# Will this change to a Trainium2 kernel pass its check?

The kernel runs 3 model parts in a row (ast, sdxl, stablelm) on the 8 cores of one Trainium2 chip. It is written with Tile and Bass and kept as a source tree under src/, which a build step joins into one file. The check builds it, runs it in the instruction-level simulator with the race detector on, and compares the outputs with a reference. The source before the change passes.

## The change

~~~diff
--- a/src/ast/attention.py
+++ b/src/ast/attention.py
@@ -17,7 +17,7 @@
     bias, banks = p.wide_of("b_o", i), k.arena.banks[4:6]
     seeds = [seed(k, bank, bias[:, at : at + n], (0, p.x[:, at : at + n])) for (_, _, at, n), bank in zip(PIECES, banks)]
     k.stream.ahead = 4
-    k.stream.window((19, 22)[i], (k.pe, k.pe.at))
+    k.stream.window((13, 15)[i], (k.pe, k.pe.at))
     filler()
     project(k, p, f"ast{i}_o", p.mix_in, PIECES, banks, seeds, HEADS.phases(p.got), meanwhile)
 
--- a/src/ast/layer.py
+++ b/src/ast/layer.py
@@ -18,7 +18,6 @@
         warm(5)
         p.early.turn(k.arena.banks[0])
     def first_steps():
-        p.ones = ones_row(k, p.K, slice(0, HEADS.units), cleared)
         p.x_mark = k.dve, k.dve.tick(nc.vector.tensor_copy(p.x[:, :WIDTH], p.x_in[:]))
     def clear_rest():
         rest = slice(HEADS.units, 5)
@@ -27,7 +26,9 @@
     for i in range(LAYERS):
         x = p.x_in if i == 0 else p.x
         if i == 0:
+            p.zeros = 0
             qkv(k, p, i, x, in_norm, dict(pair_a=first_steps, die_a=lambda: p.cols.turn(k.arena.banks[7])))
+            p.ones = ones_row(k, p.K, slice(0, HEADS.units), cleared)
         else:
             qkv(k, p, i, x, warm, dict(pair_a=lambda: memory.turn(k, sdxl)))
             tally, mark = k.exchange.left("die_b")
--- a/src/ast/mlp.py
+++ b/src/ast/mlp.py
@@ -21,7 +21,7 @@
         windows={},
     )
     share(k, p, norm, p.x, filler)
-    k.stream.window((21, 29)[i], (k.dve, k.dve.at), (k.act, k.act.at))
+    k.stream.window((27, 29)[i], (k.dve, k.dve.at), (k.act, k.act.at))
     if after_share:
         after_share()
     hidden(k, p, c, between)
--- a/src/common/attend.py
+++ b/src/common/attend.py
@@ -22,7 +22,7 @@
             k.stream.window(windows[2], (k.pe, k.pe.at + 8))
         if last:
             p.got["past"] = ex.past()
-    ready = [(k.pool, p.ones), *p.k_marks]
+    ready = [(k.pool, p.zeros), *p.k_marks]
     for eng in (nc.scalar, nc.vector):
         for name in heads.arrivals():
             ex.sent(name).wait(eng, ex.sent(name).at)
@@ -30,7 +30,7 @@
     att.run(ready, p, after_unit, v_bias)
     for name in heads.arrivals():
         p.got[name] = ex.got(name)
-    p.ones = zero_row(k, p.Q)
+    p.zeros = zero_row(k, p.Q)
     if gelu:
         nc.scalar.preload_act_table(ACTF.Gelu_apprx_tanh)
 class Attention:
@@ -71,6 +71,7 @@
             else:
                 rest.step(name)
         scores(2)
+        self.k.pool.wait(self.k.nc.tensor, p.ones)
         self.block(0, 0, 0)
         self.row(0, 1)
         self.block(0, 0, 1)
--- a/src/schedule.py
+++ b/src/schedule.py
@@ -48,7 +48,7 @@
             q.load_angles(k, nc.sync)
         stages = [lambda: s.cols.turn(k.arena.banks[6]), *lm_plan.constants(k, q, *k.arena.banks[6:8])]
         ast.run(k, a, warm, constants, more_loads, stages, s)
-        sdxl.attention(k, s, a.y0, a.x_mark, a.ones, lambda: ast.gather(k, a, y0_all))
+        sdxl.attention(k, s, a.y0, a.x_mark, a.zeros, lambda: ast.gather(k, a, y0_all))
         sdxl.rest(k, s, a.y0, lambda: lm.clear(k, q), lm.in_mlp(k, q), lambda: lm.early_biases(k, q))
         lm.norm(k, q)
         sdxl.gather(k, s, y1_all)
--- a/src/sdxl/layer.py
+++ b/src/sdxl/layer.py
@@ -5,8 +5,8 @@
 from src.sdxl.cross_attention import cross
 from src.sdxl.mlp import mlp
 from src.sdxl.self_attention import out, qkv
-def attention(k, p, y0, x_mark, ones, gather):
-    p.x_mark, p.ones = x_mark, ones
+def attention(k, p, y0, x_mark, zeros, gather):
+    p.x_mark, p.zeros, p.ones = x_mark, zeros, 0
     qkv(k, p, y0)
     attend(k, p, HEADS, windows=(13, 26, 13), after_v=gather, gelu=False)
 def rest(k, p, y0, after_share, steps, meanwhile):
~~~

## Review

The change moves the ones row of layer 0, splits p.ones into p.zeros and p.ones, and alters stream windows. What do the lines of src/common/attend.py show about who waits for p.ones and where the rows are written?

~~~text
$ cat -n src/common/attend.py | sed -n '1,80p'
1	from src.common.dims import ACTF, ALU, AXIS, BF16, DIE, HEAD, P, SCALE, UNIT
2	from src.common.consts import zero_row
3	from src.common.heads import mix_plan
4	from src.common.tally import Slot
5	def attend(k, p, heads, windows, after_v=None, gelu=True, v_bias=None):
6	    ex, nc = k.exchange, k.nc
7	    att = Attention(k, heads, p)
8	    k.stream.ahead = 4
9	    k.stream.window(windows[0], *p.k_marks)
10	    def v_sent():
11	        k.stream.ahead = 6
12	        k.stream.window(windows[1], *p.v_marks)
13	        if after_v:
14	            after_v()
15	    def after_unit(u):
16	        ex.drain("k0", "k", "v")
17	        for tally in (k.act, k.dve):
18	            tally.wait(nc.gpsimd, tally.at)
19	        last = u == heads.units - 1
20	        ex.send(heads.arrival(u), mix_plan(heads, u, p.mixT, p.mix_in), distances=range(DIE))
21	        if u == 0:
22	            k.stream.window(windows[2], (k.pe, k.pe.at + 8))
23	        if last:
24	            p.got["past"] = ex.past()
25	    ready = [(k.pool, p.ones), *p.k_marks]
26	    for eng in (nc.scalar, nc.vector):
27	        for name in heads.arrivals():
28	            ex.sent(name).wait(eng, ex.sent(name).at)
29	    p.rest.on_sent = v_sent
30	    att.run(ready, p, after_unit, v_bias)
31	    for name in heads.arrivals():
32	        p.got[name] = ex.got(name)
33	    p.ones = zero_row(k, p.Q)
34	    if gelu:
35	        nc.scalar.preload_act_table(ACTF.Gelu_apprx_tanh)
36	class Attention:
37	    def __init__(self, k, heads, p):
38	        self.k, self.h = k, heads
39	        self.Q, self.K, self.V, self.mixT, self.PT, self.mixn = p.Q, p.K, p.V, p.mixT, p.PT, p.mixn
40	        b = k.arena.banks
41	        self.s_banks, self.t_banks, self.a_bank, self.r_bank = b[0:4], b[4:6], b[6], b[7]
42	        self.turn_bank = Slot(self.r_bank.ap[:HEAD])
43	        self.turn_bank.credits = list(self.r_bank.credits)
44	        self.nm2, self.nmb, self.recs = p.maxima
45	        self.maxima, self.rows, self.row_read, self.t_marks, self.norm_marks = {}, {}, {}, {}, {}
46	        self.scored = self.exps = 0
47	    def run(self, ready, p, after_unit, v_bias):
48	        self.p, self.far_k, self.after_unit, self.v_bias = p, (p.got["k0"], p.got["k"]), after_unit, v_bias
49	        self.q_marks, rest = p.q_marks, p.rest
50	        last = self.last = self.h.units - 1
51	        steps = [(u, tb, half) for u in range(1, last + 1) for tb in range(3) for half in range(2)]
52	        later = list(rest.s.later)
53	        def meanwhile():
54	            if later:
55	                for name in later.pop(0):
56	                    rest.step(name)
57	        def scores(n=1):
58	            for step in steps[:n]:
59	                self.score(*step)
60	            del steps[:n]
61	        for name in rest.s.start:
62	            if name in ("own", "far"):
63	                for tally, mark in ready:
64	                    tally.wait(self.k.nc.tensor, mark)
65	                for tb in range(3):
66	                    self.half(tb, int(name == "far"))
67	            elif name == "row":
68	                self.row(0, 0)
69	            elif name == "warm":
70	                self.k.warm(2, self.r_bank)
71	            else:
72	                rest.step(name)
73	        scores(2)
74	        self.block(0, 0, 0)
75	        self.row(0, 1)
76	        self.block(0, 0, 1)
77	        meanwhile()
78	        scores(2)
79	        self.block(0, 1, 0)
80	        self.row(0, 2)
~~~

attend.py line 25 puts the p.ones count into ready, and lines 62 to 66 wait for it on the tensor engine before the first score blocks; line 33 then stores the zero_row count in p.ones. Which tiles does Attention.half read further down the file?

~~~text
$ cat -n src/common/attend.py | sed -n '80,159p'
80	        self.row(0, 2)
81	        self.block(0, 1, 1)
82	        meanwhile()
83	        scores(2)
84	        self.block(0, 2, 0)
85	        meanwhile()
86	        self.block(0, 2, 1)
87	        scores(2)
88	        self.row(1)
89	        scores(2)
90	        for u in range(1, last):
91	            first = u == 1
92	            self.chunk(u, 0)
93	            scores()
94	            self.before_last(u - 1)
95	            self.chunk(u, 1)
96	            if not first:
97	                self.finish(u - 1)
98	            scores()
99	            self.chunk(u, 2)
100	            if first:
101	                self.block_values(0, 0, self.a_bank)
102	            scores()
103	            self.chunk(u, 3)
104	            if first:
105	                self.block_values(0, 1, self.a_bank)
106	            scores()
107	            self.chunk(u, 4)
108	            if first:
109	                self.finish(0)
110	            scores()
111	            if not first:
112	                self.values(u, 0)
113	                self.values(u, 1)
114	            self.row(u + 1)
115	            self.chunk(u, 5)
116	            if first:
117	                self.values(u, 0)
118	                self.values(u, 1)
119	            self.values(u, 2)
120	            self.turn(u - 1)
121	            self.values(u, 3)
122	            scores()
123	        keep_up = lambda: self.k.warm(1, self.s_banks[3], 2 * P)
124	        self.block(last, 0, 0)
125	        self.before_last(last - 1)
126	        self.block(last, 0, 1)
127	        self.finish(last - 1)
128	        self.block(last, 1, 0)
129	        keep_up()
130	        self.block_values(last, 0, self.s_banks[0])
131	        self.block(last, 1, 1)
132	        keep_up()
133	        self.turn(last - 1)
134	        self.block(last, 2, 0)
135	        keep_up()
136	        self.block_values(last, 1, self.s_banks[1])
137	        self.block(last, 2, 1)
138	        keep_up()
139	        self.block_values(last, 2, self.s_banks[2])
140	        p.almost = self.k.pe, self.k.pe.at
141	        self.k.warm(2, self.t_banks[0], 2 * P)
142	        self.block_turn((0, 1), self.turn_bank, False)
143	        self.block_turn((2,), self.s_banks[3], True)
144	        self.r_bank.credits += self.turn_bank.credits
145	    def query(self, u, tb):
146	        tally, mark = self.q_marks[u]
147	        tally.wait(self.k.nc.tensor, mark)
148	        return self.Q[:, u * UNIT + tb * P : u * UNIT + (tb + 1) * P]
149	    def half(self, tb, half):
150	        k, nc = self.k, self.k.nc
151	        bank = k.arena.banks[self.p.rest.s.half_banks[tb]]
152	        if half == 1:
153	            self.far_k[0][0].wait(nc.tensor, self.far_k[0][1])
154	        q = self.query(0, tb)
155	        bank.claim(nc.tensor)
156	        k.pe.wait(nc.vector, k.pe.tick(nc.tensor.matmul(bank.ap[:, :UNIT], lhsT=q, rhs=self.K[:, half, 0, :], start=True, stop=True)))
157	        k.dve.tick(nc.vector.tensor_reduce(self.nm2[:, 0, tb, half : half + 1], bank.ap[:, :UNIT], axis=AXIS.X, op=ALU.max, negate=True))
158	        bank.give(k.dve)
159	        if half == 1:
~~~

Lines 2 and 33 of attend.py name zero_row from src/common/consts.py, whose body is not printed. What do the row helpers in that file write, on which engine, and what count do they return?

~~~text
$ cat -n src/common/consts.py | sed -n '1,70p'
1	from src.common.dims import ALU, BF16, F32, HEAD, P, UNIT
2	def identity(k):
3	    nc, ident = k.nc, k.ident
4	    m = k.pool.tick(nc.gpsimd.memset(ident[:], 1.0))
5	    k.pool.wait(nc.gpsimd, m)
6	    k.pool.tick(
7	        nc.gpsimd.affine_select(
8	            out=ident[:], in_=ident[:], pattern=[[1, P]], compare_op=ALU.is_equal, fill=0.0, base=0, channel_multiplier=-1
9	        )
10	    )
11	    k.ident_mark = k.pool.at
12	class Columns:
13	    def __init__(self, k, name, offset, parts, rows_at):
14	        self.k, self.name, self.parts, self.first = k, f"{name}_cols", parts, {}
15	        total, self.layer_cols = 0, {}
16	        for key, src in parts:
17	            n = max(row + s.shape[0] for row, _, s in src) if isinstance(src, list) else src.shape[-1] // P
18	            self.first[key] = total
19	            self.layer_cols[key] = n // 2
20	            total += n
21	        assert total <= P
22	        self.total = total
23	        self.rows = k.arena.put(f"{name}_rows", [P, P], BF16, rows_at)
24	        self.cols = k.arena.put(f"{name}_cols", [P, total], F32, offset)
25	    def load(self, queue, keys=None):
26	        for key, src in self.parts:
27	            at = self.first[key]
28	            if keys is not None and key not in keys:
29	                continue
30	            if isinstance(src, list):
31	                for row, col, s in src:
32	                    n, m = s.shape
33	                    self.k.side(self.name, self.rows[at + row : at + row + n, col : col + m], s, queue)
34	            else:
35	                n = src.shape[-1] // P
36	                self.k.side(self.name, self.rows[at : at + n, :], src.rearrange("(n p) -> n p", p=P), queue)
37	    def turn(self, bank):
38	        k, nc = self.k, self.k.nc
39	        k.loaded(self.name, nc.tensor)
40	        k.pool.wait(nc.tensor, k.ident_mark)
41	        bank.claim(nc.tensor)
42	        out = bank.ap.bitcast(BF16)[:, : self.total]
43	        m = k.pe.tick(nc.tensor.transpose(out, self.rows[: self.total, :], k.ident[: self.total, : self.total]))
44	        k.pe.wait(nc.vector, m)
45	        m = k.dve.tick(nc.vector.tensor_copy(self.cols[:], out))
46	        bank.give(k.dve)
47	        for eng in (nc.vector, nc.scalar):
48	            k.dve.wait(eng, m)
49	    def by_layer(self, key, layer, n):
50	        at = self.first[key] + 2 * n + layer
51	        return self.cols[:, at : at + 1]
52	    def get(self, key, start=0, n=1):
53	        key, layer = key if key not in self.first else (key, 0)
54	        at = self.first[key] + layer * self.layer_cols[key] + start
55	        return self.cols[:, at : at + n]
56	def clear_qk(k, Q, K, V, units):
57	    nc = k.nc
58	    k.dve.tick(nc.vector.memset(V[:, 0, :, units, HEAD:], 1.0))
59	    k.dve.tick(nc.vector.memset(Q[64:P, units.start * UNIT : units.stop * UNIT], 0.0))
60	    k.dve.tick(nc.vector.memset(K[64:P, :, units], 0.0))
61	def ones_row(k, K, units, cleared):
62	    k.dve.wait(k.nc.gpsimd, cleared)
63	    k.pool.wait(k.nc.gpsimd, k.pool.at)
64	    return k.pool.tick(k.nc.gpsimd.memset(K[64:65, :, units], 1.0))
65	def zero_row(k, Q):
66	    nc = k.nc
67	    k.pe.wait(nc.gpsimd, k.pe.at)
68	    k.pool.wait(nc.gpsimd, k.pool.at)
69	    return k.pool.tick(nc.gpsimd.memset(Q[64:65], 0.0))
~~~

Columns.turn, ones_row and zero_row were shown: ones_row (lines 61 to 64) is a gpsimd memset of row 64 of K after the cleared count and the last pool count; zero_row clears row 64 of Q. Attention.half line 156 reads every partition of K in half. The possible hazards are half or score reading row 64 of K with no order to the moved memset; K sent before ones; Q row 64 unclean with zeros at 0; the moved windows blocking. What does ast/layer.py set around the row?

~~~text
$ cat -n src/ast/layer.py | sed -n '1,70p'
1	from src.ast.attention import out, qkv
2	from src.ast.config import HEADS, LAYERS, OWN_BLOCKS, WIDTH
3	from src.ast.mlp import mlp
4	from src.common.attend import attend
5	from src.common.consts import clear_qk, ones_row
6	from src.common.dims import HEAD, OWN
7	from src.common.norm import measure
8	from src.sdxl import memory
9	def run(k, p, warm, constants, more_loads, stages, sdxl):
10	    nc = k.nc
11	    clear_qk(k, p.Q, p.K, p.V, slice(0, HEADS.units))
12	    cleared = k.dve.at
13	    loaded = k.loaded("x", nc.vector)
14	    for a in (0, 384):
15	        measure(k, p.x_in[:, a : a + 384], *loaded)
16	    k.warm(8, k.arena.banks[5])
17	    def in_norm():
18	        warm(5)
19	        p.early.turn(k.arena.banks[0])
20	    def first_steps():
21	        p.ones = ones_row(k, p.K, slice(0, HEADS.units), cleared)
22	        p.x_mark = k.dve, k.dve.tick(nc.vector.tensor_copy(p.x[:, :WIDTH], p.x_in[:]))
23	    def clear_rest():
24	        rest = slice(HEADS.units, 5)
25	        clear_qk(k, p.Q, p.K, p.V, rest)
26	        ones_row(k, p.K, rest, k.dve.at)
27	    for i in range(LAYERS):
28	        x = p.x_in if i == 0 else p.x
29	        if i == 0:
30	            qkv(k, p, i, x, in_norm, dict(pair_a=first_steps, die_a=lambda: p.cols.turn(k.arena.banks[7])))
31	        else:
32	            qkv(k, p, i, x, warm, dict(pair_a=lambda: memory.turn(k, sdxl)))
33	            tally, mark = k.exchange.left("die_b")
34	            tally.wait(nc.sync, mark)
35	            more_loads()
36	        v_bias = lambda u, i=i: p.cols.by_layer("b_v", i, u)[:HEAD]
37	        attend(k, p, HEADS, windows=(0, 22, 0), v_bias=v_bias)
38	        if i == 0:
39	            constants()
40	        if i == 0:
41	            out(k, p, i, lambda: k.warm(4, k.arena.banks[3]), lambda: k.warm(2, k.arena.banks[3]))
42	        else:
43	            out(k, p, i, lambda: memory.make(k, sdxl, stages[:3]))
44	        if i == 1:
45	            sdxl.load_wide(k, ("b_o",))
46	        if i == 0:
47	            mlp(k, p, i, False, warm, clear_rest)
48	        else:
49	            mlp(k, p, i, True, warm, between={OWN_BLOCKS - 1: lambda: [stage() for stage in stages[3:]]})
50	def gather(k, p, y0_all):
51	    tally, mark = p.x_mark
52	    tally.wait(k.nc.gpsimd, mark)
53	    k.exchange.send("y0", lambda me, to: [(p.y0[:, :], y0_all[me * OWN : (me + 1) * OWN, :])] if to == 0 else [])
54	    k.exchange.got("y0")
~~~

Attention.half line 156 was shown, but not the bodies of score, row and block. Which row of Q and K do they read or write, and with which waits?

~~~text
$ cat -n src/common/attend.py | sed -n '156,225p'
156	        k.pe.wait(nc.vector, k.pe.tick(nc.tensor.matmul(bank.ap[:, :UNIT], lhsT=q, rhs=self.K[:, half, 0, :], start=True, stop=True)))
157	        k.dve.tick(nc.vector.tensor_reduce(self.nm2[:, 0, tb, half : half + 1], bank.ap[:, :UNIT], axis=AXIS.X, op=ALU.max, negate=True))
158	        bank.give(k.dve)
159	        if half == 1:
160	            k.dve.wait(nc.vector, k.dve.at)
161	            nm = self.nm2[:, 0, tb]
162	            self.maxima[0, tb] = k.dve.tick(nc.vector.tensor_tensor(self.nmb[:, 0, tb : tb + 1], nm[:, 0:1], nm[:, 1:2], op=ALU.min))
163	    def score(self, u, tb, half):
164	        k, nc = self.k, self.k.nc
165	        self.scored += half == 0
166	        first = 2 * ((self.scored + 1) % 2)
167	        pair, q = self.s_banks[first : first + 2], self.query(u, tb)
168	        pair[half].claim(nc.tensor)
169	        if half == 1:
170	            self.far_k[1][0].wait(nc.tensor, self.far_k[1][1])
171	        ins = nc.tensor.matmul(pair[half].ap[:, :UNIT], lhsT=q, rhs=self.K[:, half, u, :], start=True, stop=True)
172	        if half == 0:
173	            return
174	        k.pe.wait(nc.vector, k.pe.tick(ins))
175	        if u >= 2:
176	            k.pe.wait(nc.vector, self.row_read[u - 2])
177	        src = k.arena.psum[:, first : first + 2, :UNIT]
178	        self.maxima[u, tb] = k.dve.tick(nc.vector.tensor_reduce(self.nmb[:, u % 2, tb : tb + 1], src, axis=AXIS.XY, op=ALU.max, negate=True))
179	        for bank in pair:
180	            bank.give(k.dve)
181	    def row(self, u, block=None):
182	        k, nc = self.k, self.k.nc
183	        blocks = range(3) if block is None else (block,)
184	        k.dve.wait(nc.tensor, self.maxima[u, blocks[-1]])
185	        self.r_bank.claim(nc.tensor)
186	        out = self.r_bank.ap[HEAD : HEAD + 1]
187	        for tb in blocks:
188	            ins = nc.tensor.matmul(out[:, tb * P : (tb + 1) * P], lhsT=self.nmb[:, u % 2, tb : tb + 1], rhs=k.ident[:], start=True, stop=True)
189	        self.row_read[u] = k.pe.tick(ins)
190	        k.pe.wait(nc.scalar, k.pe.at)
191	        a, z = blocks[0] * P, (blocks[-1] + 1) * P
192	        m = k.act.tick(nc.scalar.copy(self.Q[HEAD : HEAD + 1, u * UNIT + a : u * UNIT + z], out[:, a:z]))
193	        for tb in blocks:
194	            self.rows[u, tb] = m
195	        self.r_bank.give(k.act)
196	    def keys(self, u, c):
197	        half, c = divmod(c, 3)
198	        return self.K[:, half, u, c * P : (c + 1) * P]
199	    def exp_bank(self):
200	        self.exps += 1
201	        bank = self.t_banks[self.exps % 2]
202	        bank.claim(self.k.nc.tensor)
203	        return bank
204	    def exp(self, step, ins, bank, src, dst):
205	        k, nc, u = self.k, self.k.nc, step[0]
206	        k.pe.wait(nc.scalar, k.pe.tick(ins))
207	        self.PT[u % 2].claim(nc.scalar)
208	        self.t_marks[step] = k.act.tick(nc.scalar.activation(dst, src, ACTF.Exp, scale=SCALE))
209	        bank.give(k.act)
210	    def chunk(self, u, c):
211	        k, nc = self.k, self.k.nc
212	        k.act.wait(nc.tensor, self.rows[u, 2])
213	        bank = self.exp_bank()
214	        ins = nc.tensor.matmul(bank.ap[:, :UNIT], lhsT=self.keys(u, c), rhs=self.Q[:, u * UNIT : (u + 1) * UNIT], start=True, stop=True)
215	        self.exp((u, c), ins, bank, bank.ap[:, :UNIT], self.PT[u % 2].ap[:, c, :])
216	    def block(self, u, tb, half):
217	        k, nc = self.k, self.k.nc
218	        k.act.wait(nc.tensor, self.rows[u, tb])
219	        bank, q = self.exp_bank(), self.query(u, tb)
220	        for c in range(3):
221	            ins = nc.tensor.matmul(bank.ap[:, c * P : (c + 1) * P], lhsT=self.keys(u, 3 * half + c), rhs=q, start=True, stop=True)
222	        src = bank.ap[:, :UNIT].rearrange("p (c n) -> p c n", c=3)
223	        self.exp((u, tb, half), ins, bank, src, self.PT[u % 2].ap[:, 3 * half : 3 * half + 3, tb * P : (tb + 1) * P])
224	    def wait_values(self, far):
225	        for tally, mark in self.p.v_marks:
~~~

Attention.half line 156 and score line 171 read all partitions of K, row 64 included, while the added wait comes after scores(2) in run. The answer on row 64 of Q is that row line 192 writes it and half reads both tiles before it. What kind of wait does Tally in src/common/tally.py add, and for which marks?

~~~text
$ cat -n src/common/tally.py | sed -n '1,80p'
1	class Tally:
2	    def __init__(self, tc, name):
3	        self.sem = tc.alloc_semaphore(name)
4	        self.at = 0
5	        self.seen = {}
6	    def tick(self, ins, by=1):
7	        ins.then_inc(self.sem, by)
8	        self.at += by
9	        return self.at
10	    def expect(self, by):
11	        self.at += by
12	        return self.at
13	    def wait(self, eng, mark):
14	        if mark > self.seen.get(eng.engine, 0):
15	            eng.wait_ge(self.sem, mark)
16	            self.seen[eng.engine] = mark
17	class Slot:
18	    def __init__(self, ap):
19	        self.ap = ap
20	        self.credits = []
21	    def claim(self, eng):
22	        for tally, mark in self.credits:
23	            tally.wait(eng, mark)
24	        self.credits = []
25	    def give(self, tally, mark=None):
26	        self.credits.append((tally, tally.at if mark is None else mark))
~~~

Tally.wait is a plain semaphore wait, added only for a mark above the seen one. No line printed so far defines k_marks, pair_a or start. Which files and lines of src hold them?

~~~text
$ grep -rnE 'k_marks|q_marks|half_banks|pair_a|"own"|\.start\b' src
src/sdxl/config.py:13:START, LATER = ("v", "v", "own", "q", "far", "v", "row", "v"), (("q",),)
src/sdxl/cross_attention.py:91:            h = heads.start + 4 * half + j
src/schedule.py:38:        k.norm.start(k)
src/common/arena.py:92:        self.start = nc.sbuf_base - TOTAL if nc.sbuf_base >= TOTAL else 0
src/common/arena.py:99:        t = self.nc.alloc_sbuf_tensor_at(name, list(shape), dtype, offset=self.start + offset)
src/common/stream.py:55:            size = e.bytes if isinstance(e, Side) else e.bytes // e.chunks * (e.ahead[0].stop - e.ahead[0].start)
src/common/stream.py:106:        g, first = divmod(chunks.start, self.group)
src/common/stream.py:107:        return [(slice(0, P), chunks, self.w[:, g, first : first + chunks.stop - chunks.start])]
src/common/consts.py:59:    k.dve.tick(nc.vector.memset(Q[64:P, units.start * UNIT : units.stop * UNIT], 0.0))
src/common/attend.py:9:    k.stream.window(windows[0], *p.k_marks)
src/common/attend.py:25:    ready = [(k.pool, p.ones), *p.k_marks]
src/common/attend.py:49:        self.q_marks, rest = p.q_marks, p.rest
src/common/attend.py:61:        for name in rest.s.start:
src/common/attend.py:62:            if name in ("own", "far"):
src/common/attend.py:146:        tally, mark = self.q_marks[u]
src/common/attend.py:151:        bank = k.arena.banks[self.p.rest.s.half_banks[tb]]
src/common/attend.py:272:        k, nc, count = self.k, self.k.nc, blocks.stop - blocks.start
src/common/attend.py:309:        dst = self.mixT[self.h.mix_rows(u), at + span.start : at + span.stop]
src/common/qkv.py:3:GROUPS = (((0,), None), ((1,), "pair_a"), ((2,), "die_a"), ((3,), "die_b"))
src/common/qkv.py:8:        self.kq_banks, self.v_banks, self.half_banks = banks
src/common/qkv.py:9:        self.start, self.later, self.q_on_act = start, later, q_on_act
src/common/qkv.py:14:    p.q_marks, p.flat_marks = {}, {}
src/common/qkv.py:42:        if got == "pair_a":
src/common/qkv.py:47:    p.k_marks = [(k.dve, k.dve.at), (k.act, k.act.at)]
src/common/qkv.py:88:            p.q_marks[u] = tally, tally.at
src/common/heads.py:28:        pairs, first = self.heads.units // 2, chunks.start
src/ast/config.py:13:START = ("q", "own", "v", "v", "v", "warm", "far", "v", "row")
src/ast/layer.py:30:            qkv(k, p, i, x, in_norm, dict(pair_a=first_steps, die_a=lambda: p.cols.turn(k.arena.banks[7])))
src/ast/layer.py:32:            qkv(k, p, i, x, warm, dict(pair_a=lambda: memory.turn(k, sdxl)))
~~~

START of ast is q, own, v, v, v, warm, far, v, row, so own comes second. In src/common/qkv.py, which engines carry the sends of K and the k_marks?

~~~text
$ cat -n src/common/qkv.py | sed -n '1,80p'
1	from src.common.dims import ACTF, ALU, DIE, HEAD, OWN, P, UNIT
2	from src.common.heads import far_plan
3	GROUPS = (((0,), None), ((1,), "pair_a"), ((2,), "die_a"), ((3,), "die_b"))
4	V_CHUNKS = 3
5	class Split:
6	    def __init__(self, layer, heads, chunks, banks, start, later=(), q_on_act=False, bias=None, warm=(0, 0, 0)):
7	        self.layer, self.heads, self.chunks, self.bias, self.warm, units = layer, heads, chunks, bias, warm, heads.units
8	        self.kq_banks, self.v_banks, self.half_banks = banks
9	        self.start, self.later, self.q_on_act = start, later, q_on_act
10	        self.contents = [("k", u) for u in range(units)] + [("q", u) for u in range(units)]
11	        self.k_blocks = (units + 1) // 2
12	def kqv(k, p, s, hooks={}):
13	    units, ex, T, pool = s.heads.units, k.exchange, k.nc.tensor, k.nc.gpsimd
14	    p.q_marks, p.flat_marks = {}, {}
15	    p.got.pop("v", None)
16	    banks = [k.arena.banks[i] for i in s.kq_banks]
17	    p.rest = Rest(k, p, s, banks)
18	    flat_free = [(k.pe, k.pe.at), ex.left("sum")]
19	    for slots, got in GROUPS:
20	        if got in hooks:
21	            hooks[got]()
22	        if not got:
23	            own(k, p, s, banks)
24	            spread(k, p, slots[0], [*flat_free, *((tally, mark) for _, tally, mark in p.h_ready)])
25	            continue
26	        k.warm(s.warm[GROUPS.index((slots, got)) - 1], k.arena.banks[5])
27	        tally, mark = p.got[got]
28	        tally.wait(T, mark)
29	        spread(k, p, slots[0], [(tally, mark)])
30	        last = slots is GROUPS[-1][0]
31	        if last:
32	            for eng in (k.nc.vector, k.nc.scalar):
33	                for sent in map(ex.sent, ("k0", "k")):
34	                    sent.wait(eng, sent.at)
35	        for b in range(s.k_blocks):
36	            mark = block(k, p, s, b, slots, banks[b])
37	            if not last:
38	                continue
39	            evacuate(k, p, s, b, banks[b], mark)
40	            if b == 0:
41	                send(k, p, "k0", far_plan(slice(0, 1), K=p.K), (k.dve,))
42	        if got == "pair_a":
43	            tally, mark = p.got["past"]
44	            tally.wait(pool, mark)
45	            for _ in range(2):
46	                p.rest.step("v")
47	    p.k_marks = [(k.dve, k.dve.at), (k.act, k.act.at)]
48	    send(k, p, "k", far_plan(slice(1, units), K=p.K))
49	def send(k, p, name, plan, tallies=None):
50	    for tally in tallies or (k.dve, k.act):
51	        tally.wait(k.nc.gpsimd, tally.at)
52	    k.exchange.send(name, plan, distances=(DIE,))
53	    p.got[name] = k.exchange.got(name)
54	def own(k, p, s, banks):
55	    T, last = k.nc.tensor, len(p.h_ready) - 1
56	    for n, (c, tally, mark) in enumerate(p.h_ready):
57	        tally.wait(T, mark)
58	        w = k.stream.use_chunk(f"{s.layer}_kq", c)
59	        for b, bank in enumerate(banks):
60	            if n == 0:
61	                bank.claim(T)
62	            ins = T.matmul(bank.ap[:, :OWN], lhsT=w[:, b * P : (b + 1) * P], rhs=p.hTq[:, 0, c, :], start=n == 0, stop=n == last)
63	    k.pe.tick(ins)
64	def spread(k, p, slot, ready):
65	    for tally, mark in ready:
66	        tally.wait(k.nc.vector, mark)
67	    p.flat_marks[slot] = k.dve.tick(k.nc.vector.tensor_copy(p.h_flat[:, :, slot * OWN : (slot + 1) * OWN], p.hTq[:, slot]))
68	def block(k, p, s, b, slots, bank):
69	    w = k.stream.use(f"{s.layer}_kq")
70	    a, z = slots[0], slots[-1] + 1
71	    out = bank.ap[:, a * OWN : z * OWN].rearrange("p (s t) -> p s t", t=OWN)
72	    for c in range(s.chunks):
73	        ins = k.nc.tensor.matmul(out, lhsT=w[:, c, b * P : (b + 1) * P], rhs=p.hTq[:, a:z, c, :], start=c == 0, stop=c == s.chunks - 1)
74	    return k.pe.tick(ins)
75	def evacuate(k, p, s, b, bank, mark, engines=None):
76	    nc = k.nc
77	    for side, (eng, tally) in enumerate(engines or ((nc.vector, k.dve), (nc.scalar, k.act))):
78	        name, u = s.contents[2 * b + side]
79	        rows = slice(side * HEAD, (side + 1) * HEAD)
80	        k.pe.wait(eng, mark)
~~~

The lines of src/common/qkv.py showed k_marks on dve and act alone at line 47, and sends of K through gpsimd at lines 41 and 48, with far_plan from src/common/heads.py. Which partitions of K does far_plan send and receive?

~~~text
$ cat -n src/common/heads.py | sed -n '1,60p'
1	from src.common.dims import DIE, HEAD, OWN, P, UNIT
2	V_COLS = HEAD + 2
3	class Heads:
4	    def __init__(self, units):
5	        self.units = units
6	    def spot(self, rank, unit):
7	        rank, pairs = rank % DIE, self.units // 2
8	        return (DIE * pairs + rank // 2, rank % 2) if unit == self.units - 1 else (pairs * rank + unit // 2, unit % 2)
9	    def arrival(self, unit):
10	        return "mix_last" if unit == self.units - 1 else f"mix{unit // 2}"
11	    def arrivals(self):
12	        return list(dict.fromkeys(self.arrival(u) for u in range(self.units)))
13	    def phases(self, got):
14	        chunks = {}
15	        for unit in range(self.units):
16	            chunks.setdefault(self.arrival(unit), set()).update(self.spot(rank, unit)[0] for rank in range(DIE))
17	        return [(sorted(c), got[name]) for name, c in chunks.items()]
18	    def mix_col(self, unit):
19	        return UNIT * (unit // 2)
20	    def mix_rows(self, unit):
21	        return slice(HEAD, P) if unit % 2 else slice(0, HEAD)
22	class HeadRows:
23	    def __init__(self, w, heads, col=0, cols=None):
24	        cols = cols or w.shape[-1]
25	        self.shape, self.heads = (P, 2 * heads.units, cols), heads
26	        self.ap = w[:, col : col + cols]
27	    def parts(self, chunks):
28	        pairs, first = self.heads.units // 2, chunks.start
29	        assert chunks.stop == first + 2
30	        if first == DIE * pairs:
31	            late = self.ap.rearrange("(q r x) m -> r x q m", q=2, r=2)[:, (self.heads.units - 1) * HEAD :]
32	            return [(slice(half * HEAD, (half + 1) * HEAD), chunks, late[half]) for half in range(2)]
33	        by_rank = self.ap.rearrange("(r x) m -> x r m", r=DIE)
34	        if pairs == 1:
35	            return [(slice(0, P), chunks, by_rank[:P, first : first + 2])]
36	        return [(slice(0, P), chunks, by_rank[: 2 * P, first // 2].rearrange("(j p) m -> p j m", j=2))]
37	def far_plan(units, K=None, V=None, chunk=None):
38	    def plan(me, to):
39	        if K is not None:
40	            flat = lambda half: K[0:HEAD, half, units, :].rearrange("p u t -> p (u t)")
41	        else:
42	            flat = lambda half: V[:, half, chunk, units, :].rearrange("p u e -> p (u e)")
43	        return [(flat(0), flat(1))]
44	    return plan
45	def mix_plan(h, unit, mixT, mix_in):
46	    def plan(me, to):
47	        (chunk, half), at = h.spot(me, unit), h.mix_col(unit) + OWN * (me ^ to)
48	        return [(mixT[h.mix_rows(unit), at : at + OWN], mix_in[half * HEAD : (half + 1) * HEAD, chunk, :])]
49	    return plan
50	def token_runs(rank, first=0, count=OWN, at=None):
51	    start = OWN * rank + first if at is None else at
52	    out, done = [], 0
53	    while done < count:
54	        chunk, p = divmod(start + done, P)
55	        n = min(count - done, P - p)
56	        out.append((first + done, n, chunk, p))
57	        done += n
58	    return out
~~~

far_plan sends K rows 0 to HEAD, so row 64 leaves no core. For half and score the v and q steps could still order them: what do evacuate's tail and Rest.step make the tensor engine wait for?

~~~text
$ cat -n src/common/qkv.py | sed -n '76,150p'
76	    nc = k.nc
77	    for side, (eng, tally) in enumerate(engines or ((nc.vector, k.dve), (nc.scalar, k.act))):
78	        name, u = s.contents[2 * b + side]
79	        rows = slice(side * HEAD, (side + 1) * HEAD)
80	        k.pe.wait(eng, mark)
81	        dst = p.K[0:HEAD, 0, u, :] if name == "k" else p.Q[0:HEAD, u * UNIT : (u + 1) * UNIT]
82	        src, bias = bank.ap[rows, :UNIT], s.bias(b)[rows] if s.bias else None
83	        if eng is nc.vector:
84	            tally.tick(nc.vector.tensor_copy(dst, src) if bias is None else nc.vector.tensor_scalar(dst, src, bias, None, ALU.add))
85	        else:
86	            tally.tick(nc.scalar.copy(dst, src) if bias is None else nc.scalar.activation(dst, src, ACTF.Identity, bias=bias))
87	        if name == "q":
88	            p.q_marks[u] = tally, tally.at
89	        bank.give(tally)
90	class Rest:
91	    def __init__(self, k, p, s, banks):
92	        self.k, self.p, self.s = k, p, s
93	        self.blocks = list(zip(range(s.k_blocks, s.heads.units), banks[s.k_blocks :]))
94	        self.halves = [(n, half) for n in range(V_CHUNKS) for half in range(2)]
95	        self.v_left = k.exchange.left("v")
96	        self.on_sent = None
97	    def step(self, name):
98	        if name == "q":
99	            self.queries()
100	        else:
101	            self.values()
102	        if not (self.blocks or self.halves):
103	            self.p.h_pair_read = (self.k.pe, self.k.pe.at)
104	    def queries(self):
105	        k, s = self.k, self.s
106	        b, bank = self.blocks.pop(0)
107	        mark = block(k, self.p, s, b, range(1, DIE), bank)
108	        evacuate(k, self.p, s, b, bank, mark, 2 * ((k.nc.scalar, k.act) if s.q_on_act else (k.nc.vector, k.dve),))
109	        if not self.blocks:
110	            k.stream.release(f"{s.layer}_kq", mark)
111	    def values(self):
112	        k, p, s, nc = self.k, self.p, self.s, self.k.nc
113	        n, half = self.halves.pop(0)
114	        units, bank, w = s.heads.units, k.arena.banks[s.v_banks[n]], k.stream.use(f"{s.layer}_v")
115	        out, middle = bank.ap[:, : units * HEAD], s.chunks // 2
116	        if half == 0:
117	            k.dve.wait(nc.tensor, p.flat_marks[min(n + 1, DIE - 1)])
118	            bank.claim(nc.tensor)
119	        for c in range(middle * half, s.chunks if half else middle):
120	            h = p.h_flat[:, c, n * P : (n + 1) * P]
121	            ins = nc.tensor.matmul(out, lhsT=h, rhs=w[:, c, :], start=c == 0, stop=c == s.chunks - 1)
122	        if half == 0:
123	            return
124	        k.pe.wait(nc.scalar, k.pe.tick(ins))
125	        self.v_left[0].wait(nc.scalar, self.v_left[1])
126	        k.act.tick(nc.scalar.copy(p.V[:, 0, n, 0:units, 0:HEAD], out.rearrange("p (u e) -> p u e", u=units)))
127	        bank.give(k.act)
128	        k.act.wait(nc.gpsimd, k.act.at)
129	        k.exchange.send("v", far_plan(slice(0, units), V=p.V, chunk=n), distances=(DIE,))
130	        if not self.halves:
131	            k.stream.release(f"{s.layer}_v")
132	            p.v_marks = [(k.act, k.act.at)]
133	            p.got["v"] = k.exchange.got("v")
134	            self.on_sent()
~~~

Rest.step waits in the tensor stream on dve, banks and weights but not on pool, so no printed line orders own halves after the memset. The change also moves stream windows. How does window in src/common/stream.py gate loads, and can a smaller count make a wait that never ends?

~~~text
$ cat -n src/common/stream.py | sed -n '1,80p'
1	from src.common.arena import RING
2	from src.common.dims import P
3	from src.common.tally import Tally
4	STEP = 3200
5	AHEAD = 7
6	class Entry:
7	    def __init__(self, name, chunks, *sources):
8	        self.name, self.chunks, self.sources, cols = name, chunks, [], 0
9	        for src in sources:
10	            self.sources.append((cols, src.shape[-1], src))
11	            cols += src.shape[-1]
12	        self.cols = cols
13	        self.bytes = 2 * chunks * cols
14	        self.offset = self.ap = None
15	        self.ahead = []
16	        self.steps = []
17	        self.marks = []
18	        self.freed = None
19	class Side:
20	    def __init__(self, name, emit, size):
21	        self.name, self.emit, self.bytes = name, emit, size
22	class Stream:
23	    def __init__(self, k):
24	        self.k, self.nc, self.eng = k, k.nc, k.nc.sync
25	        self.sems = [Tally(k.tc, f"load{i}") for i in range(2 * AHEAD)]
26	        self.queue, self.resident, self.by_name, self.late = [], [], {}, []
27	        self.head = 0
28	        self.steps = []
29	        self.ahead = 3
30	    def add(self, items):
31	        self.queue += items
32	        for e in items:
33	            assert e.name not in self.by_name, e.name
34	            self.by_name[e.name] = e
35	    def use(self, name, eng=None):
36	        e = self.by_name[name]
37	        while e.ap is None or e.ahead:
38	            self.late.append(self.queue[0].name)
39	            assert self._open(), f"{name}: the ring is too small for this order"
40	            self._next()
41	        for tally, mark in e.marks:
42	            tally.wait(eng or self.nc.tensor, mark)
43	        return e.ap
44	    def use_chunk(self, name, c):
45	        e = self.by_name[name]
46	        end, tally, mark = next(s for s in e.steps if s[0] > c)
47	        tally.wait(self.nc.tensor, mark)
48	        return e.ap[:, c, :]
49	    def release(self, name, mark=None):
50	        self.by_name[name].freed = self.k.pe.at if mark is None else mark
51	    def window(self, kilobytes, *after):
52	        left = 1024 * kilobytes
53	        while self.queue and self._open():
54	            e = self.queue[0]
55	            size = e.bytes if isinstance(e, Side) else e.bytes // e.chunks * (e.ahead[0].stop - e.ahead[0].start)
56	            if size > left:
57	                return
58	            for tally, mark in after:
59	                tally.wait(self.eng, mark)
60	            self._next()
61	            left -= size
62	    def _open(self):
63	        e = self.queue[0]
64	        if isinstance(e, Side) or e.ap is not None:
65	            return True
66	        at = self.head if self.head + e.bytes <= RING else 0
67	        over = [r for r in self.resident if r.offset < at + e.bytes and r.offset + r.bytes > at]
68	        if any(r.freed is None for r in over):
69	            return False
70	        e.over = [r.freed for r in over]
71	        self.resident = [r for r in self.resident if r not in over] + [e]
72	        e.offset = at
73	        flat = self.k.arena.ring[:, at // 2 : at // 2 + e.bytes // 2]
74	        e.ap = flat.rearrange("p (c m) -> p c m", c=e.chunks)
75	        step = min([max(1, STEP // (2 * e.cols)), *(src.group for _, _, src in e.sources if isinstance(src, Grouped))])
76	        e.ahead = [slice(c, min(c + step, e.chunks)) for c in range(0, e.chunks, step)]
77	        self.head = at + e.bytes
78	        return True
79	    def _next(self):
80	        e = self.queue[0]
~~~

Window stops at its kilobytes and use loads by itself when late, so a smaller window alone makes no endless wait. The lines read did not show the shape or placement of K. Which lines of src allocate K and Q, and does the tile cover all partitions?

~~~text
$ grep -rnE '\.(K|Q)\b.*=|put\(.*[KQ]|\bidle_mark\b|arena\.put\(' src
src/sdxl/plan.py:37:        self.Q, self.K, self.V, self.PT, self.mixn, self.mix_in = ast.Q, ast.K, ast.V, ast.PT, ast.mixn, ast.mix_in
src/common/core.py:24:        self.idle_mark = self.dve.at
src/common/core.py:29:        self.dve.wait(nc.tensor, self.idle_mark)
src/common/consts.py:23:        self.rows = k.arena.put(f"{name}_rows", [P, P], BF16, rows_at)
src/common/consts.py:24:        self.cols = k.arena.put(f"{name}_cols", [P, total], F32, offset)
src/common/exchange.py:65:        k.dve.wait(self.nc.gpsimd, k.idle_mark)
src/common/attend.py:39:        self.Q, self.K, self.V, self.mixT, self.PT, self.mixn = p.Q, p.K, p.V, p.mixT, p.PT, p.mixn
src/common/attend.py:156:        k.pe.wait(nc.vector, k.pe.tick(nc.tensor.matmul(bank.ap[:, :UNIT], lhsT=q, rhs=self.K[:, half, 0, :], start=True, stop=True)))
src/common/attend.py:171:        ins = nc.tensor.matmul(pair[half].ap[:, :UNIT], lhsT=q, rhs=self.K[:, half, u, :], start=True, stop=True)
src/common/attend.py:214:        ins = nc.tensor.matmul(bank.ap[:, :UNIT], lhsT=self.keys(u, c), rhs=self.Q[:, u * UNIT : (u + 1) * UNIT], start=True, stop=True)
src/common/qkv.py:81:        dst = p.K[0:HEAD, 0, u, :] if name == "k" else p.Q[0:HEAD, u * UNIT : (u + 1) * UNIT]
src/common/residual.py:5:    k.dve.wait(nc.tensor, k.idle_mark)
src/ast/plan.py:16:        self.rows = k.arena.put("ast_early_rows", [n, GROUP * P], BF16, SHARED + SHARED_PLAN["PT0"][0])
src/ast/plan.py:17:        self.cols = k.arena.put("ast_early_cols", [P, GROUP, n], F32, KEPT + KEPT_PLAN["cols"][0])
src/ast/plan.py:62:        self.y0 = a.put("ast_y0", [OWN, WIDTH], BF16, KEPT + KEPT_PLAN["x"][0] + 3072)
src/ast/plan.py:66:        self.Q = a.shared("Q", [P, 5 * UNIT], BF16)
src/ast/plan.py:67:        self.K = a.shared("K", [P, 2, 5, UNIT], BF16)
src/stablelm/plan.py:40:        self.K, self.Q = (a.shared(n, [P, HEADS, LOCAL], BF16) for n in ("lm_K", "lm_Q"))
src/stablelm/attention.py:11:    nc.tensor.matmul(bank.ap[:PART, :near], lhsT=q, rhs=p.K[:, h, :near], start=True, stop=False)
src/stablelm/attention.py:37:    nc.tensor.matmul(near.ap[:PART, :LOCAL], lhsT=p.K[:, h, :PART], rhs=q, start=True, stop=False)
src/stablelm/attention.py:40:    nc.tensor.matmul(last, lhsT=p.K[:, h, PART:], rhs=q[:, PART:], start=True, stop=False)
src/stablelm/heads.py:71:    out = p.K if name == "k" else p.Q
~~~

K is a shared tile with P partitions. Whether tensor reads of K row 64 before the new pool wait are reported is the question of the run.

## Verdict

1. The change moves the layer-0 ones_row memset of K row 64 (consts.py line 64) behind qkv, puts p.zeros (0 in layer 0) in ready, and waits for p.ones after scores(2). Stream windows are resized.
2. Before, attend.py lines 62 to 64 made the tensor engine wait for the memset before the own halves.
3. Now ready holds pool 0, dve and act marks. half (line 156) and score (line 171) read K[:, half, u, :], all P partitions of K (ast/plan.py line 67), row 64 included, ahead of the new wait. ones_row makes gpsimd wait for the cleared dve count and earlier pool work, and the sends in qkv made it wait for dve and act counts before that; none of these is a count of the own-half or score reads. START in ast/config.py is q, own, v and so on; query and the values and queries steps (qkv.py lines 104 to 134) carry no pool wait later than the memset. Nothing orders the write with these reads: the hazard should fire.
4. Values would survive: Q row 64 is zero from clear_qk until row line 192, and blocks come after the new wait. The sends of K carry rows 0 to HEAD only.
5. Later layers: p.zeros comes from zero_row, p.ones is already seen, and sdxl's 0 is covered by the later count from a.zeros on the same gpsimd tally.
6. Windows: use loads what is late, so a deadlock is unlikely. The unordered K row 64 access weighs most: data race.

Forecast: data race.

## The check

~~~text
tile_stack_ast_sdxl_stablelm.py: 37 modules, 2747 lines
E   concourse.bass_interp.WorkerRaceCondition: Worker process crashed during simulation: 1 (exit code 1), 2 (exit code 1), 3 (exit code 1), 5 (exit code 1), 6 (exit code 1), 7 (exit code 1), 8 (exit code 1)
E   Worker 1 raised bass_rust.RaceCondition: Single-core race (core 0)
E   WRITE(timed_kernel/K_110) without proper synchronization with prior op READ(timed_kernel/K_110) which is PE instruction #98, but this WRITE is only synchronized with PE instructions through #89.
E   Prior Instruction I-2320 :  PE Matmult out=[dt.float32@psum_set+1536:[[4096, 128], [1, 384]]] in=[dt.bfloat16@timed_kernel/K_110_set:[[3840, 128], [1, 384]], dt.bfloat16@timed_kernel/Q_109_set+256:[[1920, 128], [1, 128]]] start_tensor_calc=True stop_tensor_calc=True tile_size=(128, 128) tile_position=(0, 0)  update:S[pe_done]++1 layer=timed_kernel
E   Current Instruction I-2302 :  PL Memset wait:S[pool_done]>=4 out=[dt.bfloat16@timed_kernel/K_110_set+245760:[[3840, 1], [1920, 2], [1, 1152]]] mode=Const constant=16256  update:S[pool_done]++1 layer=timed_kernel
E   Prior READ AP: PhysicalAccessPattern(ap=[[3840, 128], [1, 384]], offset=0, dtype=dt.bfloat16, dynamic_ap_info=None, memref='timed_kernel/K_110', memsetref='timed_kernel/K_110_set', shape_register=None, bass_ap=None)
E   Current WRITE AP: PhysicalAccessPattern(ap=[[3840, 1], [1920, 2], [1, 1152]], offset=245760, dtype=dt.bfloat16, dynamic_ap_info=None, memref='timed_kernel/K_110', memsetref='timed_kernel/K_110_set', shape_register=None, bass_ap=None)
E   Shadow view of prior READ:212
E   Shadow view of current WRITE:242
E   Prior Instruction Traceback:
E     File "test_sim_stack_ast_sdxl_stablelm.py", line 1161, in test_tile_stack_ast_sdxl_stablelm
E       _rtest()
E     File "test_sim_stack_ast_sdxl_stablelm.py", line 867, in test_tile_stack_ast_sdxl_stablelm
E       _ret = tile_stack_ast_sdxl_stablelm_kernel(tc, ins, outs)
E     File "src/main.py:36, in tile_stack_ast_sdxl_stablelm_kernel
E       schedule__run(tc, ins, outs)
E     File "src/schedule.py:50, in schedule__run
E       ast_layer__run(k, a, warm, constants, more_loads, stages, s)
E     File "src/ast/layer.py:38, in ast_layer__run
E       common_attend__attend(k, p, ast_config__HEADS, windows=(0, 22, 0), v_bias=v_bias)
E     File "src/common/attend.py:30, in common_attend__attend
E       att.run(ready, p, after_unit, v_bias)
E     File "src/common/attend.py:66, in run
E       self.half(tb, int(name == "far"))
E     File "src/common/attend.py:157, in half
E       k.pe.wait(nc.vector, k.pe.tick(nc.tensor.matmul(bank.ap[:, :common_dims__UNIT], lhsT=q, rhs=self.K[:, half, 0, :], start=True, stop=True)))
E   Current Instruction Traceback:
E     File "test_sim_stack_ast_sdxl_stablelm.py", line 1161, in test_tile_stack_ast_sdxl_stablelm
E       _rtest()
E     File "test_sim_stack_ast_sdxl_stablelm.py", line 867, in test_tile_stack_ast_sdxl_stablelm
E       _ret = tile_stack_ast_sdxl_stablelm_kernel(tc, ins, outs)
E     File "src/main.py:36, in tile_stack_ast_sdxl_stablelm_kernel
E       schedule__run(tc, ins, outs)
E     File "src/schedule.py:50, in schedule__run
E       ast_layer__run(k, a, warm, constants, more_loads, stages, s)
E     File "src/ast/layer.py:31, in ast_layer__run
E       p.ones = common_consts__ones_row(k, p.K, slice(0, ast_config__HEADS.units), cleared)
E     File "src/common/consts.py:64, in common_consts__ones_row
E       return k.pool.tick(k.nc.gpsimd.memset(K[64:65, :, units], 1.0))
E   caused by RuntimeError: in instruction I-2302: OpDebugInfo(OpDebugInfoData { op_name: None, tensorizer_id: None, filename: Some("tile_stack_ast_sdxl_stablelm.py"), lineno: Some(99), bass_funcname: Some("common_consts__ones_row"), kernel_name: Some("test_tile_stack_ast_sdxl_stablelm:timed_kernel"), 
E   (The other workers' errors are in this exception's `raised`, and on stderr.)
1 failed
~~~

## Finding the cause

The detector reports the gpsimd memset of K row 64 against the tensor read at attend.py line 157 as a race: the read is PE instruction 98, the write is ordered with PE instructions through 89. Does waiting for p.ones before the own halves, with the memset left behind qkv, cure it, and do the resized windows then pass?

The message names a gpsimd Memset of K (I-2302, issued by ones_row, consts.py line 64, called from layer.py line 31) and a prior tensor read of K with 128 partitions and 384 columns (I-2320, Attention.half, attend.py line 157, which is line 156 before the change). The memset is ordered only after tensor instructions through number 89, the read is number 98. The change replaced p.ones by p.zeros in ready at attend.py line 25, and p.zeros is 0 in layer 0, so the own halves run with no wait on the pool count. The wait on p.ones that the change added stands after start and scores(2). half and score read row 64 before it, while the memset now follows qkv on gpsimd and may land before, during or after those reads.

~~~diff
--- a/src/common/attend.py
+++ b/src/common/attend.py
@@ -22,7 +22,7 @@
             k.stream.window(windows[2], (k.pe, k.pe.at + 8))
         if last:
             p.got["past"] = ex.past()
-    ready = [(k.pool, p.zeros), *p.k_marks]
+    ready = [(k.pool, p.zeros), (k.pool, p.ones), *p.k_marks]
     for eng in (nc.scalar, nc.vector):
         for name in heads.arrivals():
             ex.sent(name).wait(eng, ex.sent(name).at)
@@ -71,7 +71,6 @@
             else:
                 rest.step(name)
         scores(2)
-        self.k.pool.wait(self.k.nc.tensor, p.ones)
         self.block(0, 0, 0)
         self.row(0, 1)
         self.block(0, 0, 1)
~~~

The race on K row 64 should disappear, since the tensor engine waits for the memset count before its first read of K. The memset keeps its new place after qkv, and no cycle is expected. The check likely passes.

~~~text
tile_stack_ast_sdxl_stablelm.py: 37 modules, 2746 lines
Relative error of output 0 in the simulator: 3.935e-03
Relative error of output 1 in the simulator: 4.765e-03
Relative error of output 2 in the simulator: 5.059e-03
1 passed
~~~

The fix was run again with one part left out at a time (lines of the changed kernel):
- src/common/attend.py:25: needed; without it: E   concourse.bass_interp.WorkerRaceCondition: Worker process crashed during simulation: 1 (exit code 1), 2 (exit code 1), 4 (exit code 1), 5 (exit code 1), 6 (exit code 1), 7 (exit code 1), 8 (exit c
- src/common/attend.py:74: not needed, the check passes without it.

What is left of the fix, which passes:

~~~diff
--- a/src/common/attend.py
+++ b/src/common/attend.py
@@ -22,7 +22,7 @@
             k.stream.window(windows[2], (k.pe, k.pe.at + 8))
         if last:
             p.got["past"] = ex.past()
-    ready = [(k.pool, p.zeros), *p.k_marks]
+    ready = [(k.pool, p.zeros), (k.pool, p.ones), *p.k_marks]
     for eng in (nc.scalar, nc.vector):
         for name in heads.arrivals():
             ex.sent(name).wait(eng, ex.sent(name).at)
~~~

## Why

In layer 0 the change issues the ones_row memset of row 64 of K on gpsimd after qkv, and p.zeros, there 0, replaces p.ones in ready at src/common/attend.py line 25. Attention.half then reads all partitions of K on the tensor engine before the added wait for the memset's count, which stands after scores(2). The run reported a RaceCondition on K: the memset was synchronized with PE instructions only through #89, the prior read was #98. With the p.ones entry added to ready, and the memset and windows left as changed, the check passed.

The source before the change and the version that passed both had the tensor engine wait for the layer-0 memset's count before the own-half reads of K; the version that raced had that wait after them.

Read before the verdict: src/common/attend.py:1-80, src/common/attend.py:80-159, src/common/consts.py:1-70, src/ast/layer.py:1-70, src/common/attend.py:156-225, src/common/tally.py:1-80, src/common/qkv.py:1-80, src/common/heads.py:1-60, src/common/qkv.py:76-150, src/common/stream.py:1-80.
